# Will this change to a Trainium2 kernel pass its check?

The kernel runs 3 model parts in a row (wavlm, owsm, tinymoe) on the 8 cores of one Trainium2 chip. It is written with Tile and Bass and kept as a source tree under src/, which a build step joins into one file. The check builds it, runs it in the instruction-level simulator with the race detector on, and compares the outputs with a reference. The source before the change passes.

## The change

~~~diff
--- a/src/schedule.py
+++ b/src/schedule.py
@@ -69,9 +69,9 @@
     o_attention.queries_keys(ctx)
     w_handover.send(ctx, 1)
     o_attention.attend(ctx, {
-        0: [o_attention.values], 1: [gate.statistics], 2: [gate.normalise], 3: [gate.turn],
-        4: [lambda w: gate.convolve(w, 0)], 5: [lambda w: gate.product(w, 0), lambda w: gate.convolve(w, 1)],
-        6: [lambda w: gate.product(w, 1)]})
+        0: [gate.statistics, o_attention.values], 1: [gate.normalise, gate.turn],
+        2: [lambda w: gate.convolve(w, 0), lambda w: gate.product(w, 0)],
+        3: [lambda w: gate.convolve(w, 1), lambda w: gate.product(w, 1)]})
     gate.send(ctx, 0)
     gate.send(ctx, 1)
     o_attention.send_head(ctx, 0)
~~~

## Review

The change packs the gate steps of o_attention.attend into steps 0 to 3 of src/schedule.py. The question is what runs before and after that call.

~~~text
$ cat -n src/schedule.py | sed -n '1,80p'
1	from concourse import mybir
2	from src.common import consts
3	from src.common.ctx import ACT
4	from src.common.stream import Stream
5	from src.owsm import attention as o_attention
6	from src.owsm import branch, constants, gate, local_in, merge, mlp, norm_in, norm_mid
7	from src.owsm import handover as o_handover
8	from src.owsm import loads as o_loads
9	from src.owsm import plan as o_plan
10	from src.tinymoe import attention as t_attention
11	from src.tinymoe import cache, norm, output, qkv
12	from src.tinymoe import loads as t_loads
13	from src.tinymoe import plan as t_plan
14	from src.wavlm import attention as w_attention
15	from src.wavlm import ffn, mixout, project
16	from src.wavlm import handover as w_handover
17	from src.wavlm import loads as w_loads
18	from src.wavlm import plan as w_plan
19	STAGES = (
20	    "w_load w_qkv w_attn w_out w_up w_hand o_local o_qkv o_attn o_branch o_merge o_mid o_mup o_mdown"
21	    " t_norm t_qkv t_attn t_out"
22	).split()
23	ORDERED = {mybir.EngineType.PE, mybir.EngineType.DVE, mybir.EngineType.Activation, mybir.EngineType.Pool}
24	EARLY, LATE = "w_all1 o_nr o_gsr o_mixr o_aur".split(), "o_mgr o_n2r o_x2r o_first o_mdr w_all0 o_all t_partr".split()
25	def bufs():
26	    return [*consts.bufs("w_load", "t_out"), *w_plan.bufs(), *o_plan.bufs(), *t_plan.bufs()]
27	def wavlm(ctx, stream):
28	    w_handover.declare(ctx)
29	    o_handover.declare(ctx)
30	    ctx.exchange.open(["w_mixr"], 1)
31	    w_loads.first(ctx, stream)
32	    w_loads.second(ctx, stream)
33	    o_loads.vectors(ctx, stream)
34	    t_loads.vectors(ctx, stream)
35	    consts.keep_warm(ctx, 7, 12)
36	    project.turn_x(ctx)
37	    consts.keep_warm(ctx, 7, 6)
38	    project.qkv(ctx)
39	    w_attention.attend(ctx, {half: [lambda w, half=half: project.values(w, half)] for half in range(2)})
40	    w_attention.scatter_mix(ctx)
41	    ctx.exchange.close()
42	    ctx.nc.scalar.preload_act_table(ACT.Gelu_apprx_tanh)
43	    z = mixout.begin(ctx)
44	    sent = mixout.widen(ctx)
45	    constants.columns(ctx)
46	    w_loads.third(ctx, stream, sent)
47	    z, chunks = mixout.project(ctx, z)
48	    o_loads.weights(ctx, stream)
49	    consts.keep_warm(ctx, 7, 7)
50	    mixout.first_norm(ctx, z, chunks)
51	    mixout.residual(ctx)
52	    constants.diagonals(ctx)
53	    ffn.second_norm(ctx, 1, ffn.both(ctx, 1, (6, 7), (2, 3)))
54	def owsm(ctx, stream):
55	    ctx.exchange.open(EARLY, 9)
56	    gate.clear_pads(ctx)
57	    constants.own_rows(ctx)
58	    norm_in.normalise_own(ctx)
59	    products = constants.bias_products(ctx)
60	    feed = ffn.up(ctx, 0)
61	    constants.folded_sums(ctx, *products)
62	    constants.folded_gains(ctx)
63	    t_loads.tables(ctx)
64	    norm_in.turn(ctx)
65	    constants.folded_attention_gain(ctx)
66	    t_loads.cache(ctx, stream, "k", ctx.rows_arrived)
67	    local_in.gate(ctx)
68	    local_in.product_half(ctx)
69	    o_attention.queries_keys(ctx)
70	    w_handover.send(ctx, 1)
71	    o_attention.attend(ctx, {
72	        0: [o_attention.values], 1: [gate.statistics], 2: [gate.normalise], 3: [gate.turn],
73	        4: [lambda w: gate.convolve(w, 0)], 5: [lambda w: gate.product(w, 0), lambda w: gate.convolve(w, 1)],
74	        6: [lambda w: gate.product(w, 1)]})
75	    gate.send(ctx, 0)
76	    gate.send(ctx, 1)
77	    o_attention.send_head(ctx, 0)
78	    o_attention.send_head(ctx, 1)
79	    ctx.exchange.close()
80	    output.clear(ctx)
~~~

The look showed attend at lines 71 to 74, between w_handover.send at line 70 and gate.send at lines 75 and 76, with values first in step 0. The question now is how src/owsm/attention.py uses the step table, and where the values tile is read.

~~~text
$ cat -n src/owsm/attention.py | sed -n '1,80p'
1	from src.common.attend import MIX, Attention
2	from src.common.ctx import ALU, BF16, F32
3	from src.common.exchange import GATHER
4	from src.common.matmul import accumulate, affine, transpose
5	from src.owsm.config import HEAD, HEADS, KT, SCALE, TOKENS, TT
6	from src.owsm.constants import B_K, B_Q, B_V
7	def queries_keys(ctx):
8	    nc, h, w, b = ctx.nc, ctx["o_h"], ctx["o_wqkv"], ctx["o_bcols"]
9	    banks = ctx.arena.banks(1, 2)
10	    qps, kps = (banks.take((128, TOKENS), F32, n) for n in "qk")
11	    for i, ps in enumerate((qps, kps)):
12	        accumulate(nc, ps[:], [(w[:, i, k, :], h[:, k, :]) for k in range(KT)])
13	    nc.vector.tensor_scalar(ctx.new("o_qt")[:], qps[:], b[:, B_Q : B_Q + 1], SCALE, ALU.add, ALU.mult)
14	    affine(nc, "act", ctx.new("o_kt")[:], kps[:], bias=b[:, B_K : B_K + 1])
15	    nc.gpsimd.memset(ctx.new("o_v")[:], 1.0)
16	def values(work):
17	    ctx, nc, flags, h, w, v = work.ctx, work.nc, work.flags, work.ctx["o_h"], work.ctx["o_wqkv"], work.ctx["o_v"]
18	    ps = work.spare[0]
19	    for t in range(TT):
20	        mm = accumulate(nc, ps[:, 128 * t : 128 * (t + 1)], [(h[:, k, 128 * t : 128 * (t + 1)], w[:, 2, k, :]) for k in range(KT)])
21	    out = affine(nc, "act", v[:, :, :, 0:HEAD], ps[:].rearrange("p (t h e) -> p t h e", t=TT, e=HEAD))
22	    flags.set("values", flags.hold(out, flags.set("v_in", mm)))
23	    flags.finish("v_in", h, w)
24	    flags.finish("values", v)
25	def tiles(ctx):
26	    mix, rel, v = ctx.new("o_mix"), ctx["o_rel"], ctx["o_v"]
27	    for h in range(HEADS):
28	        rows = slice(HEAD * h, HEAD * (h + 1))
29	        for j in range(TT):
30	            first = 128 * (TT - 1 - j)
31	            yield dict(q=ctx["o_qt"][rows, 128 * j : 128 * (j + 1)], k=ctx["o_kt"][rows, :], bias=rel[:, h, first : first + TOKENS],
32	                       v=[v[:, r, h, :] for r in range(TT)], out=mix[:, j, rows])
33	def turned_view(bank):
34	    return bank[:].bitcast(BF16)[:, 0:TOKENS].rearrange("p (t x) -> p t x", t=TT)
35	def turn_head(work, h):
36	    ctx, nc, flags, rows = work.ctx, work.nc, work.flags, slice(HEAD * h, HEAD * (h + 1))
37	    mixt = ctx.new(f"o_mixt{h}")
38	    ps = turned_view(work.spare[h])
39	    flags.wait(nc.tensor, (f"product{h}", 1))
40	    for i in (TT * h + TT - 2, TT * h + TT - 1):
41	        flags.wait(nc.tensor, work.written[i])
42	    for j in range(TT):
43	        last = transpose(nc, ps[rows, j, :], ctx["o_mix"][:, j, rows], ctx["ident"][:])
44	    turned = flags.set("head", last)
45	    out = affine(nc, "dve", mixt[rows, :], ps[rows].rearrange("p j t -> p (j t)"), bias=ctx["o_bcols"][rows, B_V : B_V + 1])
46	    flags.set(f"head{h}", flags.hold(out, turned))
47	    flags.finish(f"head{h}", mixt, work.spare[h], ctx["o_bcols"])
48	    flags.finish("head", ctx["o_mix"], ctx["ident"])
49	def send_head(ctx, h):
50	    rows = slice(HEAD * h, HEAD * (h + 1))
51	    ctx.exchange.send(ctx["o_mixr"][rows], ctx[f"o_mixt{h}"][rows, :], GATHER)
52	def attend(ctx, gate_steps):
53	    ctx.new("o_stats")
54	    inputs = [ctx[n] for n in ("o_qt", "o_kt", "o_rel", "o_v")]
55	    work = Attention(ctx, "o", list(tiles(ctx)), inputs, ctx["o_mix"], ((0, 1, 2), (3, 4), (5,)),
56	                     "aggregated shifted root normalised gate_in dve_gate act_gate conv product0 product1 head head0 head1")
57	    work.spare = [ctx.arena.bank(b, (128, TOKENS), F32, "spare") for b in (6, 7)]
58	    between = {step: [*more] for step, more in gate_steps.items()}
59	    for h in range(HEADS):
60	        between.setdefault(TT * (h + 1) - 1 + MIX, []).append(lambda w, h=h: turn_head(w, h))
61	    work.run(between)
~~~

The question is which tiles and engines the gate functions statistics, normalise, turn, convolve, product and send use.

~~~text
$ cat -n src/owsm/gate.py | sed -n '1,80p'
1	from src.common.ctx import ALU, BF16, F32
2	from src.common.exchange import GATHER
3	from src.common.matmul import accumulate, affine, transpose
4	from src.owsm.config import EPS, HALF, PAD, TAPS, TOKENS, TT
5	def clear_pads(ctx):
6	    ctx.nc.gpsimd.memset(ctx.new("o_ut")[:], 0.0)
7	    ctx.nc.gpsimd.memset(ctx.new("o_pair")[:], 0.0)
8	def statistics(work):
9	    ctx, nc, flags, small = work.ctx, work.nc, work.flags, work.ctx["o_stats"]
10	    for t in range(TT):
11	        last = nc.vector.bn_aggr(small[:, 2 * t : 2 * t + 2], ctx["o_gsr"][:, :, 6 * t : 6 * t + 6])
12	    r, var = small[:, 8 : 8 + TT], small[:, 1 : 2 * TT : 2]
13	    shifted = nc.gpsimd.tensor_scalar(r, var, 1.0, EPS, ALU.mult, ALU.add)
14	    flags.hold(shifted, flags.set("aggregated", last))
15	    root = nc.gpsimd.tensor_tensor(r, r, ctx["minus_half"][:, 0:TT], ALU.pow)
16	    flags.set("root", flags.hold(root, flags.set("shifted", shifted)))
17	    flags.finish("aggregated", ctx["o_gsr"])
18	    flags.finish("root", ctx["minus_half"])
19	def normalise(work):
20	    ctx, nc, flags, small = work.ctx, work.nc, work.flags, work.ctx["o_stats"]
21	    gn = ctx.new("o_gn")
22	    for t in range(TT):
23	        out = nc.vector.tensor_scalar(gn[:, t, :], ctx["o_gate"][:, t, :], small[:, 2 * t : 2 * t + 1], small[:, 8 + t : 9 + t], ALU.subtract, ALU.mult)
24	        if t == 0:
25	            flags.hold(out, ("root", 1))
26	    flags.set("normalised", out)
27	    flags.finish("normalised", small, ctx["o_gate"])
28	def turn(work):
29	    ctx, nc, flags = work.ctx, work.nc, work.flags
30	    ut, chan = ctx["o_ut"], ctx["o_chan32"]
31	    flags.wait(nc.tensor, ("normalised", 1))
32	    for i, side in enumerate(("dve", "act")):
33	        ps = work.spare[i][:].bitcast(BF16)[:, 0:TOKENS].rearrange("p (t x) -> p t x", t=TT)
34	        for t in range(TT):
35	            last = transpose(nc, ps[:, t, :], ctx["o_gn"][:, t, i:HALF:2], ctx["ident"][:])
36	        turned = flags.set("gate_in", last)
37	        dst = ut[:, i, PAD : PAD + TOKENS].rearrange("p (t x) -> p t x", t=TT)
38	        out = affine(nc, side, dst, ps, chan[:, 0, i : i + 1], chan[:, 1, i : i + 1])
39	        flags.set(f"{side}_gate", flags.hold(out, turned))
40	        flags.finish(f"{side}_gate", chan, ut)
41	    flags.finish("gate_in", ctx["o_gn"], ctx["ident"])
42	def convolve(work, i):
43	    ctx, nc, flags = work.ctx, work.nc, work.flags
44	    flags.wait(nc.tensor, (("dve_gate", "act_gate")[i], 1))
45	    taps = [(ctx["o_diag"][:, i, j, :], ctx["o_ut"][:, i, j : j + TOKENS]) for j in range(TAPS)]
46	    flags.set("conv", accumulate(nc, work.spare[i][:], taps))
47	    flags.finish("conv", ctx["o_diag"], ctx["o_ut"])
48	def product(work, i):
49	    ctx, nc, flags, ps, au = work.ctx, work.nc, work.flags, work.spare[i], work.ctx.new(f"o_au{i}")
50	    flags.set(f"product{i}", flags.hold(nc.vector.tensor_tensor(au[:], ps[:], ctx["o_at"][:, i, :], ALU.mult), ("conv", i + 1)))
51	    flags.finish(f"product{i}", au, ps, ctx["o_at"])
52	def send(ctx, i):
53	    ctx.exchange.send(ctx["o_aur"][:, i, :, :], ctx[f"o_au{i}"][:], GATHER)
~~~

The two looks showed that values (lines 16 to 24 of src/owsm/attention.py) and gate.turn (lines 28 to 41 of src/owsm/gate.py) both write work.spare[0], bank 6, and turn's PE wait is on normalised. What does Attention.run in src/common/attend.py put between them?

~~~text
$ cat -n src/common/attend.py | sed -n '1,80p'
1	from src.common.ctx import BF16, F32
2	from src.common.matmul import accumulate, affine, transpose
3	from src.common.softmax import exp_rows, minus_max
4	from src.common.sync import Flags
5	TURN, MIX = 2, 3
6	SIDES = ("dve", "act")
7	class Attention:
8	    def __init__(self, ctx, name, tiles, inputs, out, banks, more=""):
9	        arena, self.ctx, self.nc, self.work = ctx.arena, ctx, ctx.nc, tiles
10	        self.keys = tiles[0]["k"].shape[-1]
11	        self.kt = self.keys // 128
12	        s, t, o = banks
13	        self.s = [arena.bank(b, (128, self.keys), F32, "s") for b in s]
14	        self.t = [arena.bank(b, (128, self.kt, 128), BF16, "pt") for b in t]
15	        self.o = [arena.bank(b, (128, 65), F32, "o") for b in o]
16	        self.p = [ctx.new(f"{name}_p{i}") for i in range(3)]
17	        self.pt = [ctx.new(f"{name}_pt{i}") for i in range(3)]
18	        self.soft = ctx.new(f"{name}_soft")
19	        self.flags = Flags(ctx, "scored maximum exp turned dve act mixed inverse dve_out act_out v_in values " + more)
20	        self.inputs, self.out, self.copied, self.written = inputs, out, {}, {}
21	    def col(self, c, i):
22	        at = c * len(self.work) + i
23	        return self.soft[:, at : at + 1]
24	    def scores(self, i):
25	        w, s, flags = self.work[i], self.s[i % len(self.s)], self.flags
26	        scored = flags.set("scored", accumulate(self.nc, s[:], [(self.ctx["flip"][:], w["bias"]), (w["q"], w["k"])]))
27	        flags.set("maximum", flags.hold(minus_max(self.nc, self.col(0, i), s[:]), scored))
28	    def exp(self, i):
29	        flags, p = self.flags, self.p[i % 3]
30	        flags.set("exp", flags.hold(exp_rows(self.nc, p[:], self.s[i % len(self.s)][:], self.col(0, i)), ("maximum", i + 1)))
31	    def turn(self, i):
32	        flags, p, ps, pt = self.flags, self.p[i % 3], self.t[i % 2], self.pt[i % 3]
33	        flags.wait(self.nc.tensor, ("exp", i + 1))
34	        for r in range(self.kt):
35	            last = transpose(self.nc, ps[:, r, :], p[:, 128 * r : 128 * (r + 1)], self.ctx["ident"][:])
36	        side, turned = SIDES[i % 2], flags.set("turned", last)
37	        self.copied[i] = flags.set(side, flags.hold(affine(self.nc, side, pt[:], ps[:]), turned))
38	    def mix(self, i):
39	        flags, w, pt, o = self.flags, self.work[i], self.pt[i % 3], self.o[i % len(self.o)]
40	        if i == 0:
41	            flags.wait(self.nc.tensor, ("values", flags.counts["values"]))
42	        flags.wait(self.nc.tensor, self.copied[i])
43	        if i >= len(self.o):
44	            flags.wait(self.nc.tensor, self.written[i - len(self.o)])
45	        mixed = flags.set("mixed", accumulate(self.nc, o[:], [(pt[:, r, :], w["v"][r]) for r in range(self.kt)]))
46	        inverse = flags.set("inverse", flags.hold(self.nc.vector.reciprocal(self.col(1, i), o[:, 64:65]), mixed))
47	        side = SIDES[1 - i % 2]
48	        out = affine(self.nc, side, w["out"], o[:, 0:64], scale=self.col(1, i))
49	        self.written[i] = flags.set(f"{side}_out", flags.hold(out, inverse))
50	    def run(self, between=None):
51	        n, flags, done = len(self.work), self.flags, {}
52	        with self.ctx.tc.tile_critical(name="attend", done=done):
53	            for i in range(n + MIX):
54	                if i < n:
55	                    self.scores(i)
56	                if 0 <= i - TURN < n:
57	                    self.turn(i - TURN)
58	                if 0 <= i - MIX < n:
59	                    self.mix(i - MIX)
60	                if i < n:
61	                    self.exp(i)
62	                for more in (between or {}).get(i, ()):
63	                    more(self)
64	            flags.finish("scored", self.ctx["flip"], *self.inputs)
65	            flags.finish("exp", *self.s)
66	            flags.finish("turned", *self.p)
67	            flags.finish("mixed", self.ctx["ident"], *self.pt, *self.inputs)
68	            for side in SIDES:
69	                flags.finish(side, *self.t)
70	                flags.finish(f"{side}_out", self.out, self.soft, *self.o)
71	            flags.done(done)
~~~

Lines 40 to 42 of src/common/attend.py put a PE wait on values in mix(0), emitted at step 3 ahead of the extra work; gate.turn at step 1 would precede it. The hazards to weigh are bank 6 between values and turn, the waits on conv and gates, and queue order. What do set, hold and wait in src/common/sync.py do?

~~~text
$ cat -n src/common/sync.py | sed -n '1,80p'
1	class Flags:
2	    def __init__(self, ctx, names):
3	        names, pool = names.split(), ctx.semaphores
4	        pool += [ctx.tc.alloc_semaphore(f"flag{i}") for i in range(len(pool), len(names))]
5	        self.sems = dict(zip(names, pool))
6	        self.counts = dict.fromkeys(self.sems, 0)
7	        self.tiles = {n: [] for n in self.sems}
8	    def set(self, name, instruction):
9	        instruction.then_inc(self.sems[name], 1)
10	        self.counts[name] += 1
11	        return name, self.counts[name]
12	    def wait(self, engine, event):
13	        name, value = event
14	        engine.wait_ge(self.sems[name], value)
15	    def hold(self, instruction, event):
16	        name, value = event
17	        instruction.wait_op(self.sems[name], value, "sem-ge")
18	        return instruction
19	    def finish(self, name, *tiles):
20	        self.tiles[name] += [t[:] for t in tiles]
21	    def done(self, into):
22	        for name, sem in self.sems.items():
23	            if self.counts[name]:
24	                into[(sem, self.counts[name])] = self.tiles[name]
~~~

The question is which engine queue minus_max and exp_rows each enter.

~~~text
$ cat -n src/common/softmax.py | sed -n '1,50p'
1	from src.common.ctx import ACT, ALU, AXIS
2	def minus_max(nc, out, scores):
3	    return nc.vector.tensor_reduce(out, scores, AXIS.X, ALU.max, negate=True)
4	def exp_rows(nc, out, scores, neg_max, row_sum=None):
5	    return nc.scalar.activation(out, scores, ACT.Exp, bias=neg_max, scale=1.0, accum_out=row_sum)
~~~

The look at src/owsm/gate.py did not show what affine, accumulate and transpose emit. The question is which engine each of them uses, and whether any of them adds a wait of its own.

~~~text
$ cat -n src/common/matmul.py | sed -n '1,60p'
1	from src.common.ctx import ACT, ALU
2	def accumulate(nc, out, pairs, start=True, stop=True):
3	    last = len(pairs) - 1
4	    for i, (lhsT, rhs) in enumerate(pairs):
5	        done = nc.tensor.matmul(out, lhsT, rhs, start=start and i == 0, stop=stop and i == last)
6	    return done
7	def transpose(nc, out, in_, ident):
8	    return nc.tensor.transpose(out, in_, ident)
9	def affine(nc, engine, out, in_, scale=None, bias=None):
10	    tensor = nc.gpsimd if engine == "pool" else nc.vector
11	    if engine == "act":
12	        if scale is None and bias is None:
13	            return nc.scalar.copy(out, in_)
14	        return nc.scalar.activation(out, in_, ACT.Identity, bias=0.0 if bias is None else bias, scale=1.0 if scale is None else scale)
15	    if scale is None and bias is None:
16	        return tensor.tensor_copy(out, in_)
17	    if bias is None:
18	        return tensor.tensor_scalar(out, in_, scale, None, ALU.mult)
19	    if scale is None:
20	        return tensor.tensor_scalar(out, in_, bias, None, ALU.add)
21	    return tensor.tensor_scalar(out, in_, scale, bias, ALU.mult, ALU.add)
~~~

The question is what src/owsm/config.py sets TOKENS, TT, HEADS and KT to.

~~~text
$ grep -rnE = src/owsm/config.py
2:TOKENS, DIM, WIDE = 384, 1024, 2048
3:HEADS, HEAD = 2, 64
4:OWN = SPREAD
5:KT = DIM // 128
6:TT = TOKENS // 128
7:EPS = 1e-5
8:SCALE = 0.125
9:BIAS_WIDTH, ZERO = 767, 383
10:HALF = 256
11:TAPS, PAD = 9, 4
12:MERGE_TAPS = 3
13:REPEAT = 256
15:    every = ("core_a", "core_b", "hbm")
16:    out = {f"owsm_{k}": (None, every) for k in ("w_q", "w_k", "w_v", "w_o", "w_out", "taps", "w_mup")}
17:    out |= {f"owsm_{k}": (every,) for k in ("b_q", "b_k", "b_v", "b_o", "b_out", "g_s", "b_s", "b_mup")}
18:    out |= {f"owsm_{k}": (every, None) for k in ("pos_bias", "w_mdown")}
~~~

sync.py shows that hold and wait place semaphore waits, and that done fills in final counts with their tiles; config.py gives TT 3, TOKENS 384. The question is which lines of the docs speak of a race, and whether critical sections are covered there.

~~~text
$ grep -rnE '[Rr]ace' docs
(library or docs, not printed)
~~~

docs/SKILL.md pointed to 02-tile.md, Critical sections. The question is where that section stands.

~~~text
$ grep -rnE '[Cc]ritical section|tile_critical' docs/trainium-docs/programming-models/02-tile.md
(library or docs, not printed)
~~~

In 02-tile.md the section on critical sections starts at line 116. What do the docs say of done?

~~~text
$ cat -n docs/trainium-docs/programming-models/02-tile.md | sed -n '116,172p'
(library or docs, not printed)
~~~

02-tile.md says that inside a tile_critical body Tile puts no wait from one of its instructions to another; with done= it still holds a body instruction for earlier work on its tensors. The open question is whether the check reports bank 6, used by values on ACT and turn on PE.

## Verdict

1. The change moves gate.turn from step 3 to step 1, one step after o_attention.values. Both use work.spare[0], bank 6 (src/owsm/attention.py lines 18 and 57, src/owsm/gate.py line 33).
2. Before, mix(0) ran at step 3 ahead of the extra work. Its PE wait on values (src/common/attend.py lines 40 and 41) stood before the transposes, so the ACT copy of line 21 of src/owsm/attention.py had read the bank.
3. Now turn's PE wait is normalised (gate.py line 31). Its chain is DVE bn_aggr, Pool shifted and root, DVE tensor_scalar, and DVE minus_max waits on scored. The first exp wait is in turn(0) at step 2, and mix(0) follows at step 3.
4. Tile adds no wait from one instruction of the body to another. The transposes write 384 BF16, 768 bytes, of the 1536 bytes that ACT reads: an unordered PE write and ACT read of one bank.
5. Closed: convolve waits dve_gate or act_gate, product waits conv i+1, and turn_head waits product at steps 5 and 8 (3-1+3, 6-1+3), after products at steps 2 and 3.
6. Queue order: waits name events emitted earlier, so a deadlock is unlikely.
7. Step 4 weighs most: a race on bank 6.

Forecast: data race.

## The check

~~~text
tile_stack_wavlm_owsm_tinymoe.py: 47 modules, 1712 lines
E   concourse.bass_interp.WorkerRaceCondition: Worker process crashed during simulation: 2 (exit code 1), 4 (exit code 1), 6 (exit code 1), 7 (exit code 1)
E   Worker 2 raised bass_rust.PsumBankConflict: PSUM bank conflict (core 1): PE WRITE(spare_68_2194) and the earlier Activation READ(spare_68_2194) both use PSUM bank 6, partitions 0-31, and nothing orders them: the earlier instruction is Activation instruction #58 and engine PE is only synchronized with Activation instructions through #56. Two engines may not access one 2048-byte PSUM bank within the same 32-partition quadrant at the same time, reads included and whether or not their bytes overlap (here partitions 0-127 on Activation and 0-127 on PE): the bank is one single-ported RAM per partition and the hardware does not arbitrate. On trn2 the NEFF runs to completion and NRT reports TRAINIUM_NC_ERROR_TYPE_PSUM_COLLISION (NRT_EXEC_COMPLETED_WITH_ERR, code 1004), a colliding read can return corrupted data and a colliding Activation or DVE write is mostly dropped; measured for every pairing of a PE write, an Activation read or write and a DVE read or write in one block, clean across quadrants and across banks. Order the two with a semaphore wait, or put them on different banks. (neu
E   Prior Instruction I-2231 : ACT TensorCopy wait:S[flag10]>=3 out=[dt.bfloat16@o_v_1600_set:[[390, 128], [65, 6], [1, 64]]] in=[dt.float32@spare_68_2194_set:[[384, 128], [1, 384]]]  update:S[flag11]++1 layer=timed_kernel
E   Current Instruction I-2241 :  PE Matmult wait:S[DMAHOSTGEN2_88]>=32 out=[dt.bfloat16@spare_68_2194_set:[[768, 128], [1, 128]]] in=[dt.bfloat16@ident_109_set:[[128, 128], [1, 128]], dt.bfloat16@o_gn_2236_set:[[768, 128], [2, 128]]] start_tensor_calc=True stop_tensor_calc=True is_transpose=True tile_size=(128, 128) tile_position=(0, 0)  layer=timed_kernel
E   Prior READ AP: PhysicalAccessPattern(ap=[[384, 128], [1, 384]], offset=0, dtype=dt.float32, dynamic_ap_info=None, memref='spare_68_2194', memsetref='spare_68_2194_set', shape_register=None, bass_ap=None)
E   Current WRITE AP: PhysicalAccessPattern(ap=[[768, 128], [1, 128]], offset=0, dtype=dt.bfloat16, dynamic_ap_info=None, memref='spare_68_2194', memsetref='spare_68_2194_set', shape_register=None, bass_ap=None)
E   Prior Instruction Traceback:
E     File "test_sim_stack_wavlm_owsm_tinymoe.py", line 1161, in test_tile_stack_wavlm_owsm_tinymoe
E       _rtest()
E     File "test_sim_stack_wavlm_owsm_tinymoe.py", line 867, in test_tile_stack_wavlm_owsm_tinymoe
E       _ret = tile_stack_wavlm_owsm_tinymoe_kernel(tc, ins, outs)
E     File "src/main.py:16, in tile_stack_wavlm_owsm_tinymoe_kernel
E       schedule__run(ctx)
E     File "src/schedule.py:126, in schedule__run
E       schedule__tinymoe(ctx, stream, schedule__owsm(ctx, stream))
E     File "src/schedule.py:71, in schedule__owsm
E       owsm_attention__attend(ctx, {
E     File "src/owsm/attention.py:61, in owsm_attention__attend
E       work.run(between)
E     File "src/common/attend.py:63, in run
E       more(self)
E     File "src/owsm/attention.py:21, in owsm_attention__values
E       out = common_matmul__affine(nc, "act", v[:, :, :, 0:owsm_config__HEAD], ps[:].rearrange("p (t h e) -> p t h e", t=owsm_config__TT, e=owsm_config__HEAD))
E     File "src/common/matmul.py:13, in common_matmul__affine
E       return nc.scalar.copy(out, in_)
E   Current Instruction Traceback:
E     File "test_sim_stack_wavlm_owsm_tinymoe.py", line 1161, in test_tile_stack_wavlm_owsm_tinymoe
E       _rtest()
E     File "test_sim_stack_wavlm_owsm_tinymoe.py", line 867, in test_tile_stack_wavlm_owsm_tinymoe
E       _ret = tile_stack_wavlm_owsm_tinymoe_kernel(tc, ins, outs)
E     File "src/main.py:16, in tile_stack_wavlm_owsm_tinymoe_kernel
E       schedule__run(ctx)
E     File "src/schedule.py:126, in schedule__run
E       schedule__tinymoe(ctx, stream, schedule__owsm(ctx, stream))
E     File "src/schedule.py:71, in schedule__owsm
E       owsm_attention__attend(ctx, {
E     File "src/owsm/attention.py:61, in owsm_attention__attend
E       work.run(between)
E     File "src/common/attend.py:63, in run
E       more(self)
...
E       last = common_matmul__transpose(nc, ps[:, t, :], ctx["o_gn"][:, t, i:owsm_config__HALF:2], ctx["ident"][:])
E     File "src/common/matmul.py:8, in common_matmul__transpose
E       return nc.tensor.transpose(out, in_, ident)
E   (The other workers' errors are in this exception's `raised`, and on stderr.)
1 failed
~~~

## Finding the cause

The run ended in PsumBankConflict on bank 6: the transpose of gate.turn against the ACT copy at line 21 of src/owsm/attention.py, which answers the question about bank 6. Does a PE wait on values in gate.turn, in src/owsm/gate.py, order the two and let the run pass?

The message names a PE WRITE and an earlier Activation READ of the spare tile in PSUM bank 6: the transpose called from gate.turn and the copy at src/owsm/attention.py line 21. PE is synchronized with Activation through instruction 56, while the copy is 58. In the changed table line "0: [gate.statistics, o_attention.values], 1: [gate.normalise, gate.turn]" turn follows values by one step. Its wait at src/owsm/gate.py line 31 is on normalised, which comes from DVE and depends on Pool but not on the copy. The PE wait on values stands in mix(0), src/common/attend.py line 41, which is reached at step 3; formerly turn came after it. The patch gives turn its own PE wait on values and leaves the packed steps in place.

~~~diff
--- a/src/owsm/gate.py
+++ b/src/owsm/gate.py
@@ -28,6 +28,7 @@
 def turn(work):
     ctx, nc, flags = work.ctx, work.nc, work.flags
     ut, chan = ctx["o_ut"], ctx["o_chan32"]
+    flags.wait(nc.tensor, ("values", 1))
     flags.wait(nc.tensor, ("normalised", 1))
     for i, side in enumerate(("dve", "act")):
         ps = work.spare[i][:].bitcast(BF16)[:, 0:TOKENS].rearrange("p (t x) -> p t x", t=TT)
~~~

The check likely passes. The wait names the one values increment set at step 0 by ACT, before turn at step 1, so it orders the copy before the transposes and adds no cycle. Later users of banks 6 and 7 keep their waits on the gate, conv and product flags.

~~~text
tile_stack_wavlm_owsm_tinymoe.py: 47 modules, 1713 lines
Relative error of output 0 in the simulator: 3.132e-03
Relative error of output 1 in the simulator: 5.435e-03
Relative error of output 2 in the simulator: 6.024e-03
1 passed
~~~

## Why

In src/owsm/attention.py, values fills work.spare[0], PSUM bank 6, on PE and copies it out on Activation. gate.turn in src/owsm/gate.py then writes transposes into the same bank. The change moved turn from step 3 to step 1. Its PE wait, on normalised, does not cover that copy, and the PE wait on values stands in mix(0), which src/common/attend.py emits at step 3. The changed kernel stopped with PsumBankConflict on bank 6, between the copy and a transpose. With a PE wait on values added in turn and the packed steps kept, the check passed. Turn's reuse of bank 6 held where a PE wait on values stood ahead of its transposes, in mix(0) before the change and in turn in the version that passed, and failed where none did.

Read before the verdict: src/schedule.py:1-80, src/owsm/attention.py:1-80, src/owsm/gate.py:1-80, src/common/attend.py:1-80, src/common/sync.py:1-80, src/common/softmax.py:1-50, src/common/matmul.py:1-60, docs/trainium-docs/programming-models/02-tile.md:116-172.
